# Will this change to a Trainium2 kernel pass its check?

The kernel runs 3 model parts in a row (tinystar, lstm, stablelm) on the 8 cores of one Trainium2 chip. It is written with Tile and Bass and kept as a source tree under src/, which a build step joins into one file. The check builds it, runs it in the instruction-level simulator with the race detector on, and compares the outputs with a reference. The source before the change passes.

## The change

~~~diff
--- a/src/duet.py
+++ b/src/duet.py
@@ -59,8 +59,8 @@
             (self.drive(1, high), self.own_inputs, self.columns, self.pump(3), self.drive(2, low), self.turn(2), self.decode.prepare),
             (self.product(0), self.drive(2, (2,)), self.first_rows, self.pump(2), self.drive(2, (3,)), self.turned_rows(0), self.turn(4)),
             (self.statistics, self.pump(3), self.drive(3, (0, 1, 2)), self.turn(2)),
-            (self.own_columns, self.pump(2), self.qkv(0), self.drive(3, (3,))),
-            (self.pump(2), self.qkv(1), self.product(1), self.rotate),
+            (self.own_columns, self.pump(3), self.qkv(0), self.drive(3, (3,))),
+            (self.pump(3), self.qkv(1), self.product(1), self.rotate),
             (self.queries, self.scores(0), self.pump(3), self.turned_rows(1), self.scores(1), self.rows(0, 1), self.weigh(0), self.weigh(1)),
             (self.pump(6), self.scores(2), self.scores(3), self.rows(2, 3), self.spread(0), self.spread(1), self.weigh(2), self.weigh(3),
              self.qkv(2), self.mixed(0), self.mixed(1), self.spread(2), self.spread(3), self.product(2)),
--- a/src/schedule.py
+++ b/src/schedule.py
@@ -32,7 +32,7 @@
     for slot, loads in ((0, w_q), (1, w_k), (6, (c0, *w_v))):
         for load in loads:
             load.over(slots[slot])
-    return [*first, *second[:3], w_back, w_in, h0a, h0b, b_in, w_own, *second[3:], c0, b_row, *keys[:12], *w_q, *w_k, *keys[12:],
+    return [*first, *second[:3], w_back, w_in, h0a, h0b, b_in, w_own, *second[3:], c0, b_row, *keys[:12], *w_q, *keys[12:], *w_k,
             *values[:8], *w_v, *values[8:], *w_o]
 def run(tc, ins, outs):
     nc = tc.nc
--- a/src/tinystar/layers.py
+++ b/src/tinystar/layers.py
@@ -3,16 +3,16 @@
 def run(lanes, arena, c, p, stream, exchange, ins, vectors, rows, y, tail, keys):
     gap = start.run(lanes, arena, c, p, stream, ins, vectors, (*p.rows, *rows))
     for l in range(LAYERS):
-        project.run(lanes, arena, c, p, l, stream, (1, 0)[l])
+        project.run(lanes, arena, c, p, l)
         exchange.gather(p.kvall[l][:], p.kv[:])
         if l == 0:
-            start.later(lanes, arena, c, p, ins, gap, vectors)
-        attend.run(lanes, arena, c, p, l, stream, (13, 14)[l])
+            start.later(lanes, arena, c, p, gap)
+        attend.run(lanes, arena, c, p, l, stream, (14, 16)[l])
         if l == 0:
             start.second_vectors(lanes, arena, c, p)
             lanes.nc.gpsimd.memset(p.qt[E:E + 1, :, :], 0.0)
         if l == 0:
-            ffn.run(lanes, arena, c, p, l, stream, exchange, (1, 2, 1))
+            ffn.run(lanes, arena, c, p, l, stream, exchange, (1, 1, 0))
         else:
-            ffn.run(lanes, arena, c, p, l, stream, exchange, (2, 2, 0), y, tail, lambda s: keys.turn(s, 14))
+            ffn.run(lanes, arena, c, p, l, stream, exchange, (2, 0, 0), y, tail, lambda s: keys.turn(s, 14))
 
--- a/src/tinystar/load.py
+++ b/src/tinystar/load.py
@@ -48,7 +48,7 @@
     up = view("tinystar_w_up")
     down = ins["tinystar_w_down"][l, :, :].rearrange("(b p k) n -> b p k n", p=P, k=KT)
     w_o = ins["tinystar_w_o"][l, :, :].rearrange("(u k e) n -> u e k n", u=2, e=E)
-    loads = [p.slots.load(view("tinystar_w_q"), LONG), p.slots.halves(w_o[0], w_o[1], LONG if l else RUN)]
+    loads = [p.slots.load(view("tinystar_w_q"), LONG), p.slots.halves(w_o[0], w_o[1], LONG)]
     run = RUN if l else LONG
     return loads + [p.slots.load(up[:, :, b * D:(b + 1) * D], run) for b in range(BLOCKS)] + [p.slots.load(down[b], run) for b in range(BLOCKS)]
 def loads(ins, p, l):
--- a/src/tinystar/project.py
+++ b/src/tinystar/project.py
@@ -29,7 +29,7 @@
     s.done(s.dve, arena.pairs[0])
     s.done(s.pe, p.wkv[l], arena.pairs[0])
 def queries(s, arena, p, l, w, tiles):
-    nc, counts = s.lanes.nc, []
+    nc = s.lanes.nc
     for n in range(HEADS // 2):
         out = arena.bank(2 + n)[:, 0:P]
         s.claim(s.pe, 2 + n)
@@ -45,12 +45,10 @@
                 lane.mark(nc.scalar.activation(dst, src, Act.Identity, bias=bias, scale=SCALE))
             s.give(2 + n, lane)
             s.done(lane, arena.pairs[1 + n // 2])
-        counts.append(ready)
     s.done(s.pe, p.ht, *arena.pairs[1:])
     s.done(s.dve, p.qt, p.vec[l])
     s.done(s.act, p.qt, p.vec[l])
-    return counts
-def run(lanes, arena, c, p, l, stream, loads):
+def run(lanes, arena, c, p, l):
     norm.power(lanes, c, p)
     with Section(lanes, f"project{l}") as s:
         tiles = normed(s, arena, c, p, l, G_A, B_A)
@@ -58,12 +56,10 @@
         keys_values(s, arena, p, l, tiles)
         s.done(s.pe, p.xn, c.ident)
         w = p.slots.take()
-        counts = queries(s, arena, p, l, w, tiles)
+        queries(s, arena, p, l, w, tiles)
         warm(s, arena, 1, c.ident[:], w[:, 0, 0:512], 7)
         p.slots.free(s, w)
         c.table(s, Act.Exp)
-        s.sp.wait(s.pe, counts[2])
-        stream.pump(s, loads)
         s.done(s.dve, p.ht, p.rstd)
         s.done(s.act, p.ht)
 
--- a/src/tinystar/start.py
+++ b/src/tinystar/start.py
@@ -48,13 +48,13 @@
         load.first_columns(s, arena, c, p, 0, 4, vectors)
         s.done(s.pe, arena.pairs[2], c.ident)
         s.done(s.dve, arena.pairs[2])
-    return gap
-def later(lanes, arena, c, p, ins, gap, vectors):
-    with Section(lanes, "masks") as s:
-        masks(s, arena, c, p, gap)
         load.other_vectors(s, ins, p, 0, vectors)
         load.first_vectors(s, ins, p, 1, vectors)
         load.other_vectors(s, ins, p, 1, vectors)
+    return gap
+def later(lanes, arena, c, p, gap):
+    with Section(lanes, "masks") as s:
+        masks(s, arena, c, p, gap)
         s.done(s.pe, p.mask, c.ident)
 def second_vectors(lanes, arena, c, p):
     with Section(lanes, "vectors") as s:
~~~

## Review

The change moves stream pumps, reorders keys against w_k, and moves vector loads into the start section. How does src/schedule.py build the list of stream loads, and which slot does each load overwrite?

~~~text
$ cat -n src/schedule.py | sed -n '1,52p'
1	from src.common.arena import Arena
2	from src.common.consts import Consts
3	from src.common.exchange import Exchange
4	from src.common.order import Lanes
5	from src.common.stream import RING, Stream, split
6	from src.duet import Duet
7	from src.outputs import Outputs
8	from src.lstm import load as lstm_load
9	from src.lstm import start as lstm_start
10	from src.lstm.config import STEPS
11	from src.lstm.plan import Plan as LstmPlan
12	from src.stablelm import load as stablelm_load
13	from src.stablelm.keys import Keys
14	from src.stablelm.plan import Plan as StablelmPlan
15	from src.tinystar import layers as tinystar
16	from src.tinystar import load as tinystar_load
17	from src.tinystar.plan import Plan as TinystarPlan
18	SENDS = 2 + 2 * 2 + 2 + STEPS + 1 + 1 + STEPS // 2 + 2 + 2
19	DMAS = RING + 4
20	def all_loads(ins, c, ts, ls, sl):
21	    first, second = tinystar_load.loads(ins, ts, 0), tinystar_load.loads(ins, ts, 1)
22	    keys = stablelm_load.cache(sl.raw, ins["stablelm_k_past"], lambda out, src: split(out, src, 4))
23	    values = stablelm_load.cache(sl.values, ins["stablelm_v_past"], lambda out, src: split(out, src, 4))
24	    w_q, w_k, w_v, w_o = stablelm_load.weights(ins, sl)
25	    slots = ts.slots.tensors
26	    for i, load in enumerate(values[12:]):
27	        load.over(sl.keys[i])
28	    for i, slot in ((0, 5), (2, 2), (4, 3), (6, 4)):
29	        for load in values[i:i + 2]:
30	            load.over(slots[slot])
31	    w_back, w_in, h0a, h0b, c0, b_row, b_in, w_own = lstm_load.loads(ins, c, ls)
32	    for slot, loads in ((0, w_q), (1, w_k), (6, (c0, *w_v))):
33	        for load in loads:
34	            load.over(slots[slot])
35	    return [*first, *second[:3], w_back, w_in, h0a, h0b, b_in, w_own, *second[3:], c0, b_row, *keys[:12], *w_q, *w_k, *keys[12:],
36	            *values[:8], *w_v, *values[8:], *w_o]
37	def run(tc, ins, outs):
38	    nc = tc.nc
39	    arena, lanes = Arena(nc), Lanes(tc, DMAS)
40	    ts, ls, sl = TinystarPlan(arena), LstmPlan(arena), StablelmPlan(arena)
41	    stream = Stream(lanes)
42	    def first(s, c):
43	        tinystar_load.first(s, ins, c, ts, lanes.dma())
44	    c = Consts(lanes, arena, first)
45	    outputs = Outputs(nc, outs, c.pid)
46	    stream.add(all_loads(ins, c, ts, ls, sl))
47	    keys, vectors = Keys(sl), lanes.dma()
48	    buffers = [*(t[:] for t in (*ts.kvall, *ts.htx, ts.partx, *ls.xt, *ls.state, sl.x, *sl.mixall, *sl.y2all)), *outputs.buffers()]
49	    with Exchange(tc, SENDS, buffers) as exchange:
50	        hand_over = lambda s, ready: lstm_start.turned(s, arena, c, ls, ready)
51	        tinystar.run(lanes, arena, c, ts, stream, exchange, ins, vectors, (ls.b_in, sl.bias), ls.y0, hand_over, keys)
52	        Duet(lanes, arena, c, ls, sl, keys, stream, exchange, ins, vectors).run(outputs)
~~~

What do pump, take, free and over do in src/common/stream.py?

~~~text
$ cat -n src/common/stream.py | sed -n '1,45p'
1	RING = 10
2	RUN, LONG = 512, 1536
3	def split(out, in_, n):
4	    return [(out[:, i:i + n], in_[:, i:i + n]) for i in range(0, out.shape[1], n)]
5	class Load:
6	    def __init__(self, tensor, *copies, run=None):
7	        self.tensor, self.copies, self.names, self.run = tensor, copies, [tensor.name], run
8	    def over(self, *tensors):
9	        self.names += [t.name for t in tensors]
10	        return self
11	class Slots:
12	    def __init__(self, tensors):
13	        self.tensors, self.put, self.got = tensors, 0, 0
14	    def free(self, s, *tensors):
15	        s.hand(s.pe, *tensors)
16	        for t in tensors:
17	            s.give(t.name, s.pe)
18	    def load(self, view, run=RUN):
19	        self.put += 1
20	        t = self.tensors[(self.put - 1) % len(self.tensors)]
21	        return Load(t, *split(t[:], view, 1 if run == RUN else 2), run=run)
22	    def halves(self, low, high, run=RUN):
23	        load, n = self.load(low), 1 if run == RUN else 2
24	        half = load.tensor.shape[0] // 2
25	        return Load(load.tensor, *split(load.tensor[0:half], low, n), *split(load.tensor[half:], high, n), run=run)
26	    def take(self):
27	        self.got += 1
28	        return self.tensors[(self.got - 1) % len(self.tensors)]
29	class Stream:
30	    def __init__(self, lanes):
31	        self.lanes = lanes
32	        self.rings = [lanes.dma() for i in range(RING)]
33	        self.loads, self.sent = [], 0
34	    def add(self, loads):
35	        self.loads += loads
36	    def pump(self, s, n=1):
37	        for load in self.loads[self.sent:self.sent + n]:
38	            lane = self.rings[self.sent % RING]
39	            s.sp.wait(lane, lane.n)
40	            s.claim(s.sp, *load.names)
41	            for out, in_ in load.copies:
42	                s.load(lane, out, in_, run=load.run)
43	            s.hand(lane, load.tensor)
44	            s.arrivals.setdefault(load.tensor.name, []).append((lane, lane.n))
45	            self.sent += 1
~~~

stream.py showed that pump waits for its ring lane, claims the names of the load, then hands the tensor over and appends its arrival; schedule.py showed the slots and over names. How do claim, give, hand, arrivals and wait work in src/common/order.py?

~~~text
$ cat -n src/common/order.py | sed -n '1,76p'
1	class Lane:
2	    def __init__(self, engine, sem):
3	        self.engine, self.sem, self.n, self.seen = engine, sem, 0, {}
4	    def mark(self, inst, by=1):
5	        inst.then_inc(self.sem, by)
6	        self.n += by
7	        return self.n
8	    def wait(self, other, n):
9	        if n > self.seen.get(other, 0):
10	            self.engine.wait_ge(other.sem, n)
11	            self.seen[other] = n
12	    def wait_self(self):
13	        self.wait(self, self.n)
14	class Lanes:
15	    def __init__(self, tc, dmas):
16	        nc = tc.nc
17	        self.tc, self.nc = tc, nc
18	        self.spare = [tc.alloc_semaphore(f"dma{i}") for i in range(dmas)]
19	        self.pe = Lane(nc.tensor, tc.alloc_semaphore("lane_pe"))
20	        self.act = Lane(nc.scalar, tc.alloc_semaphore("lane_act"))
21	        self.dve = Lane(nc.vector, tc.alloc_semaphore("lane_dve"))
22	        self.pool = Lane(nc.gpsimd, tc.alloc_semaphore("lane_pool"))
23	        self.sp = Lane(nc.sync, None)
24	        self.dmas = []
25	    def dma(self):
26	        lane = Lane(None, self.spare.pop(0))
27	        self.dmas.append(lane)
28	        return lane
29	class Section:
30	    def __init__(self, lanes, name):
31	        self.lanes, self.name, self.keys, self.credits, self.arrivals = lanes, name, {}, {}, {}
32	        self.ends, self.hands, self.banks = {}, [], {}
33	        self.pe, self.act, self.dve, self.pool, self.sp = lanes.pe, lanes.act, lanes.dve, lanes.pool, lanes.sp
34	    def _all(self):
35	        return [self.pe, self.act, self.dve, self.pool, self.sp, *self.lanes.dmas]
36	    def __enter__(self):
37	        for lane in self._all():
38	            lane.n, lane.seen = 0, {}
39	        self.guard = self.lanes.tc.tile_critical(name=self.name, done=self.keys)
40	        self.guard.__enter__()
41	        return self
42	    def done(self, lane, *tensors):
43	        self.banks.update({(lane, t.name): (lane.n, t) for t in tensors if t.name.startswith("banks")})
44	        self.ends.setdefault(lane, {}).update((t.name, t) for t in tensors if not t.name.startswith("banks"))
45	    def hand(self, lane, *tensors, skip=0):
46	        self.hands.append((lane, lane.n + skip, tensors))
47	    def alone(self, c, lane, *tensors):
48	        self.hand(lane, *tensors)
49	        lane.mark(lane.engine.copy(c.spark[:], c.minus_half[:]) if lane is self.act else lane.engine.engine_nop())
50	    def early(self, lane, *tensors):
51	        lane.engine.clobber_nop([lane.engine.lower_ap(t[:]) for t in tensors])
52	    def give(self, what, lane, n=None):
53	        self.credits.setdefault(what, []).append((lane, lane.n if n is None else n))
54	    def claim(self, lane, *what):
55	        for one in what:
56	            for other, n in self.credits.pop(one, ()):
57	                lane.wait(other, n)
58	    def arrived(self, lane, tensor):
59	        for dma, n in self.arrivals.get(tensor.name, ()):
60	            lane.wait(dma, n)
61	    def load(self, lane, out, in_, *tensors, engine=None, run=None):
62	        cap = {"max_dma_last_dim": run} if run else {}
63	        n = lane.mark((engine or self.lanes.nc.sync).dma_start(out=out, in_=in_, **cap), 16)
64	        if tensors:
65	            self.done(lane, *tensors)
66	        return n
67	    def __exit__(self, *args):
68	        if args[0] is None:
69	            for (lane, _), (n, bank) in self.banks.items():
70	                self.keys.setdefault((lane.sem, n), []).append(bank[:])
71	            for lane, n, tensors in self.hands:
72	                self.keys.setdefault((lane.sem, min(n, lane.n)), []).extend(t[:] for t in tensors)
73	            for lane in self._all():
74	                if lane.n:
75	                    self.keys.setdefault((lane.sem, lane.n), []).extend(t[:] for t in self.ends.get(lane, {}).values())
76	        return self.guard.__exit__(*args)
~~~

It is still open where loads are pumped in the last phase. Which row of src/duet.py pumps how many loads, and which of its steps use the keys, w_q and w_k?

~~~text
$ cat -n src/duet.py | sed -n '1,80p'
1	from src.common import norm
2	from src.common.order import Section
3	from src.common.types import Act
4	from src.common.warm import warm
5	from src.lstm import cell, project, start, steps
6	from src.stablelm import attend, heads, load, output
7	class Duet:
8	    def __init__(self, lanes, arena, c, ls, sl, keys, stream, exchange, ins, vectors):
9	        self.lanes, self.arena, self.c, self.ls, self.sl, self.stream, self.exchange = lanes, arena, c, ls, sl, stream, exchange
10	        self.keys, self.decode = keys, attend.Decode(lanes.nc, arena, c, sl)
11	        self.own, self.vectors, self.ins = lanes.dma(), vectors, ins
12	    def turn(self, n):
13	        return lambda s: self.keys.turn(s, n)
14	    def pump(self, n):
15	        return lambda s: self.stream.pump(s, n)
16	    def drive(self, i, quarters, step=(0, 1)):
17	        return lambda s: cell.drive(s, self.arena, self.c, self.ls, i, quarters, step)
18	    def second_drive(self, s):
19	        self.drive(0, range(4), (1,))(s)
20	    def columns(self, s):
21	        load.columns(s, self.arena, self.c, self.sl, 4)
22	    def warm(self, n):
23	        def piece(s):
24	            warm(s, self.arena, 5, self.c.ident[:], self.ls.w_back[:, 0, :], n)
25	            s.done(s.pe, self.c.ident)
26	        return piece
27	    def own_inputs(self, s):
28	        project.own_columns(s, self.c, self.ls, s.dve)
29	    def product(self, i):
30	        return lambda s: project.product(s, self.arena, self.c, self.ls, i, 7)
31	    def turned_rows(self, i):
32	        return lambda s: project.turned(s, self.arena, self.c, self.ls, i, 7)
33	    def first_rows(self, s):
34	        project.first_rows(s, self.arena, self.c, self.ls, 6)
35	    def statistics(self, s):
36	        heads.statistics(s, self.sl)
37	    def own_columns(self, s):
38	        load.own_input(s, self.c, self.sl, self.own)
39	    def qkv(self, part):
40	        return lambda s: heads.project(s, self.arena, self.c, self.sl, part)
41	    def rotate(self, s):
42	        heads.rotate(s, self.sl)
43	    def queries(self, s):
44	        heads.spread(s, self.arena, self.c, self.sl, self.decode)
45	    def scores(self, g):
46	        return lambda s: self.decode.scores(s, g)
47	    def rows(self, *groups):
48	        return lambda s: self.decode.rows(s, *groups)
49	    def weigh(self, g):
50	        return lambda s: self.decode.weigh(s, g)
51	    def spread(self, g):
52	        return lambda s: self.decode.spread(s, g)
53	    def mixed(self, g):
54	        return lambda s: self.decode.mix(s, g)
55	    def pieces(self):
56	        low, high = (0, 1), (2, 3)
57	        return (
58	            (self.second_drive, self.pump(3), self.drive(1, low), self.turn(4)),
59	            (self.drive(1, high), self.own_inputs, self.columns, self.pump(3), self.drive(2, low), self.turn(2), self.decode.prepare),
60	            (self.product(0), self.drive(2, (2,)), self.first_rows, self.pump(2), self.drive(2, (3,)), self.turned_rows(0), self.turn(4)),
61	            (self.statistics, self.pump(3), self.drive(3, (0, 1, 2)), self.turn(2)),
62	            (self.own_columns, self.pump(2), self.qkv(0), self.drive(3, (3,))),
63	            (self.pump(2), self.qkv(1), self.product(1), self.rotate),
64	            (self.queries, self.scores(0), self.pump(3), self.turned_rows(1), self.scores(1), self.rows(0, 1), self.weigh(0), self.weigh(1)),
65	            (self.pump(6), self.scores(2), self.scores(3), self.rows(2, 3), self.spread(0), self.spread(1), self.weigh(2), self.weigh(3),
66	             self.qkv(2), self.mixed(0), self.mixed(1), self.spread(2), self.spread(3), self.product(2)),
67	        )
68	    def sends(self):
69	        ls, sl, gather = self.ls, self.sl, self.exchange.gather
70	        rows = lambda i: lambda: self.outputs.rows(self.exchange, ls, i)
71	        tokens, store = lambda: self.outputs.tokens(self.exchange, ls), self.outputs
72	        return ((), (), (lambda: gather(sl.x[:], ls.first[:]),), (), (rows(0),), (), (rows(1), lambda: store.store_rows(0)), (tokens,))
73	    def run(self, outputs):
74	        self.outputs = outputs
75	        lanes, arena, c, ls, sl = self.lanes, self.arena, self.c, self.ls, self.sl
76	        start.send_inputs(ls, self.exchange)
77	        with Section(lanes, "start_state") as s:
78	            start.start_state(s, arena, c, ls)
79	            c.table(s, Act.Exp)
80	            load.small(s, self.ins, sl, self.vectors)
~~~

schedule.py line 21 takes the first loads from src/tinystar/load.py. How many loads does each layer give, in which slot order, and which lanes do first_vectors and other_vectors use?

~~~text
$ cat -n src/tinystar/load.py | sed -n '1,55p'
1	import concourse.bass as bass
2	from src.common.stream import LONG, RUN, Load
3	from src.common.types import P, Alu
4	from src.tinystar.config import B_A, B_KV, B_M, B_Q, B_UP, BLOCKS, D, E, G_A, G_M, HEADS, KT, SCALE
5	def first(s, ins, c, p, lane):
6	    view = ins["tinystar_x"].rearrange("(i c) d -> i c d", c=8)[:, bass.ds(c.pid, 1), :]
7	    return s.load(lane, p.tokens[:], view.rearrange("i c d -> i (c d)"), p.tokens)
8	def key_value_weights(ins, p, l):
9	    view = lambda name: ins[name][l, :, :].rearrange("(p k) n -> p k n", k=KT)
10	    return Load(p.wkv[l], (p.wkv[l][:, :, 0:E], view("tinystar_w_k")), (p.wkv[l][:, :, E:P], view("tinystar_w_v")))
11	def first_vectors(s, ins, p, l, lane, engine=None):
12	    load = lambda out, in_: s.load(lane, out, in_, engine=engine)
13	    for at, name in ((G_A, "g_a"), (B_A, "b_a")):
14	        load(p.vec16[l][:, at:at + KT], ins["tinystar_" + name][l, :].rearrange("(p k) -> p k", k=KT))
15	    heads = ins["tinystar_b_q"][l, :].rearrange("(h e) -> h e", e=E)
16	    for h, name in enumerate(("b_k", "b_v")):
17	        cols = slice(h * E, (h + 1) * E)
18	        load(p.vrows[l][0:HEADS, cols], heads)
19	        load(p.vrows[l][HEADS:HEADS + 1, cols], ins["tinystar_" + name][l:l + 1, :])
20	    s.done(lane, p.vrows[l], p.vec16[l])
21	def other_vectors(s, ins, p, l, lane):
22	    load = lambda out, in_: s.load(lane, out, in_)
23	    for at, name in ((G_M, "g_m"), (B_M, "b_m")):
24	        load(p.other16[l][:, at - G_M:at - G_M + KT], ins["tinystar_" + name][l, :].rearrange("(p k) -> p k", k=KT))
25	    up = ins["tinystar_b_up"][l, :].rearrange("(b p k) -> p b k", p=P, k=KT)
26	    load(p.other16[l][:, B_UP - G_M:].rearrange("p (b k) -> p b k", k=KT), up)
27	    for h, name in enumerate(("b_o", "b_down")):
28	        load(p.rows[l][0:1, h * D:(h + 1) * D], ins["tinystar_" + name][l:l + 1, :])
29	    s.done(lane, p.rows[l], p.other16[l])
30	def first_columns(s, arena, c, p, l, bank, lane):
31	    nc = s.lanes.nc
32	    n = HEADS + 1
33	    ps = arena.bank16(bank)[:, 0:n]
34	    s.pe.wait(lane, lane.n)
35	    k = s.pe.mark(nc.tensor.transpose(ps, p.vrows[l][:], c.ident[0:n, 0:n]))
36	    s.done(s.pe, p.vrows[l])
37	    s.dve.wait(lane, lane.n)
38	    s.dve.mark(nc.vector.tensor_copy(p.vec[l][:, 0:G_M], p.vec16[l][:]))
39	    s.dve.wait(s.pe, k)
40	    s.dve.mark(nc.vector.tensor_scalar(p.vec[l][:, B_Q:B_KV], ps[:, 0:HEADS], SCALE, None, Alu.mult))
41	    s.dve.mark(nc.vector.tensor_copy(p.vec[l][:, B_KV:B_KV + 1], ps[:, HEADS:n]))
42	    s.done(s.dve, p.vec[l], p.vec16[l])
43	def other_columns(s, p, l):
44	    s.dve.mark(s.lanes.nc.vector.tensor_copy(p.vec[l][:, G_M:B_Q], p.other16[l][:]))
45	    s.done(s.dve, p.vec[l], p.other16[l])
46	def blocks(ins, p, l):
47	    view = lambda name: ins[name][l, :, :].rearrange("(p k) n -> p k n", k=KT)
48	    up = view("tinystar_w_up")
49	    down = ins["tinystar_w_down"][l, :, :].rearrange("(b p k) n -> b p k n", p=P, k=KT)
50	    w_o = ins["tinystar_w_o"][l, :, :].rearrange("(u k e) n -> u e k n", u=2, e=E)
51	    loads = [p.slots.load(view("tinystar_w_q"), LONG), p.slots.halves(w_o[0], w_o[1], LONG if l else RUN)]
52	    run = RUN if l else LONG
53	    return loads + [p.slots.load(up[:, :, b * D:(b + 1) * D], run) for b in range(BLOCKS)] + [p.slots.load(down[b], run) for b in range(BLOCKS)]
54	def loads(ins, p, l):
55	    return [key_value_weights(ins, p, l), *blocks(ins, p, l)]
~~~

The change moves three calls that load vectors into the start section. What does src/tinystar/start.py do around them, and how many loads does it pump?

~~~text
$ cat -n src/tinystar/start.py | sed -n '1,67p'
1	from src.common import moves, norm
2	from src.common.order import Section
3	from src.common.types import F32, P, Alu
4	from src.common.warm import warm
5	from src.tinystar import load
6	from src.tinystar.config import E, EPS, NEG, PARTS, ROWS
7	def gaps(nc, gap):
8	    for g in range(P // ROWS):
9	        nc.gpsimd.iota(gap[ROWS * g:ROWS * (g + 1), :], [[-128, 2], [-1, 8], [-8, 16]], base=0, channel_multiplier=8,
10	                       allow_small_or_imprecise_dtypes=True)
11	def rows_beyond(s, p):
12	    nc = s.lanes.nc
13	    s.dve.mark(nc.vector.memset(p.qt[E:P, :, :], 0.0))
14	    s.dve.mark(nc.vector.memset(p.kt[E:P, :, :], 1.0))
15	    s.dve.mark(nc.vector.memset(p.vt[:, :, E:], 1.0))
16	    s.done(s.dve, p.qt, p.kt, p.vt)
17	def masks(s, arena, c, p, gap):
18	    nc = s.lanes.nc
19	    s.dve.mark(nc.vector.tensor_scalar(gap[:], gap[:], c.core[:, 0:1], 0.0, Alu.add, Alu.is_ge))
20	    s.dve.wait_self()
21	    n = s.dve.mark(nc.vector.tensor_scalar(p.mask[:], gap[:], 1.0, -NEG, Alu.subtract, Alu.mult))
22	    s.pe.wait(s.dve, n)
23	    ps = arena.bank16(6)[:, 0:2 * P]
24	    n = moves.turn(s, c, ps, [p.mask[:, j * P:(j + 1) * P] for j in range(2)])
25	    moves.copy_after(s, s.act, p.maskt[:].rearrange("p j n -> p (j n)"), ps, (s.pe, n))
26	    s.done(s.dve, gap, p.mask, c.core)
27	    s.done(s.act, p.maskt, arena.pairs[3])
28	    s.done(s.pe, arena.pairs[3])
29	def run(lanes, arena, c, p, stream, ins, vectors, rows):
30	    nc = lanes.nc
31	    gap = arena.region("act", skip=36 * 1024).take("gap", [P, 2 * P], F32)
32	    gaps(nc, gap)
33	    for t in rows:
34	        nc.gpsimd.memset(t[:], 0.0)
35	    with Section(lanes, "start") as s:
36	        load.first_vectors(s, ins, p, 0, vectors, nc.scalar)
37	        stream.pump(s, 2)
38	        c.load_core(s)
39	        rows_beyond(s, p)
40	        s.pe.wait(s.dve, s.dve.n - 2)
41	        warm(s, arena, 0, c.ident[E:P, :], p.qt[E:P, 0, :], 8)
42	        s.done(s.pe, p.qt)
43	        norm.stats(s, [p.tokens[:, part] for part in PARTS], p, EPS)
44	        for part, x in zip(PARTS, p.x):
45	            moves.copy(s, s.act, x[:], p.tokens[:, part])
46	        s.done(s.act, p.tokens, *p.x)
47	        s.done(s.dve, p.tokens)
48	        load.first_columns(s, arena, c, p, 0, 4, vectors)
49	        s.done(s.pe, arena.pairs[2], c.ident)
50	        s.done(s.dve, arena.pairs[2])
51	    return gap
52	def later(lanes, arena, c, p, ins, gap, vectors):
53	    with Section(lanes, "masks") as s:
54	        masks(s, arena, c, p, gap)
55	        load.other_vectors(s, ins, p, 0, vectors)
56	        load.first_vectors(s, ins, p, 1, vectors)
57	        load.other_vectors(s, ins, p, 1, vectors)
58	        s.done(s.pe, p.mask, c.ident)
59	def second_vectors(lanes, arena, c, p):
60	    with Section(lanes, "vectors") as s:
61	        load.other_columns(s, p, 0)
62	        load.other_columns(s, p, 1)
63	        load.first_columns(s, arena, c, p, 1, 5, Arrived())
64	        s.done(s.pe, arena.pairs[2], c.ident)
65	        s.done(s.dve, arena.pairs[2])
66	class Arrived:
67	    n = 0
~~~

start.py lines 36 to 48 issue layer 0 vectors from nc.scalar and wait for that lane, and the change adds loads on that lane; hazards: mixed increments on the vectors lane, pump order against slot frees, keys[12:] before w_k. What does src/tinystar/attend.py do with stream?

~~~text
$ cat -n src/tinystar/attend.py | sed -n '90,168p'
90	        if new:
91	            self.claim(bank)
92	        for i, j in enumerate(unit):
93	            for m in range(first, 4):
94	                at = (i * (4 - first) + m - first) * P
95	                last = nc.tensor.matmul(self.arena.bank(bank)[:, m * P:m * P + E + 1], lhsT=p.pt[n % 4][:, at:at + P], rhs=p.vt[:, j, 0:E + 1],
96	                                        start=new and i == 0, stop=j == 0 and m == 3, skip_group_check=True)
97	        self.mixed[g, unit] = s.pe.mark(last)
98	    def divide(self, g):
99	        s, nc, p = self.s, self.nc, self.p
100	        ps = self.arena.bank(6 + g % 2).rearrange("p (m n) -> p m n", n=P)
101	        s.dve.wait(s.pe, self.mixed[g, UNITS[-1]])
102	        s.dve.mark(nc.vector.reciprocal(p.inv[:], ps[:, :, E]))
103	        s.dve.wait_self()
104	        if g:
105	            s.dve.wait(s.pe, self.back[g - 1])
106	        self.divided[g] = s.dve.mark(nc.vector.tensor_tensor(p.quotient[:], ps[:, :, 0:E], p.inv[:].unsqueeze(2).to_broadcast([P, 4, E]), Alu.mult))
107	        self.readers[6 + g % 2] = (s.dve, self.divided[g])
108	    def settle(self, g):
109	        s, nc, p = self.s, self.nc, self.p
110	        ps = self.arena.bank16(3)[0:E, 0:4 * P]
111	        out, ident = ps.rearrange("p (h m i) -> p m h i", h=PER, i=ROWS), self.c.ident[:].rearrange("p (h i) -> p h i", i=ROWS)
112	        self.claim(3)
113	        s.pe.wait(s.dve, self.divided[g])
114	        for m in range(4):
115	            last = nc.tensor.transpose(out[:, m], p.quotient[:, m, :], ident)
116	        self.back[g] = s.pe.mark(last)
117	        heads = [upper(4 * g + h) for h in range(PER)]
118	        for u in sorted({u for u, _ in heads}):
119	            h0, n = [u for u, _ in heads].index(u), sum(v == u for v, _ in heads)
120	            k = heads[h0][1]
121	            src = ps[:, h0 * P:(h0 + n) * P].rearrange("p (h i) -> p h i", i=P)
122	            self.readers[3] = (s.dve, moves.copy_after(s, s.dve, p.mix[u * E:(u + 1) * E, k:k + n, :], src, (s.pe, self.back[g])))
123	    def finish(self):
124	        s, p, (b01, b23, b45, b67) = self.s, self.p, self.arena.pairs
125	        s.done(s.pe, p.qt, p.kt, p.kvall[self.l], p.vrow, p.vt, p.top, p.mask, p.maskt, p.quotient, self.c.ident, *p.pt, b01, b23, b45, b67)
126	        s.done(s.act, p.vt, p.qt, *p.pt, b23, b45)
127	        s.done(s.dve, p.mix, p.top, p.inv, p.quotient, b01, b23, b67)
128	def run(lanes, arena, c, p, l, stream, loads):
129	    with Section(lanes, f"attend{l}") as s:
130	        a = Attend(s, arena, c, p, l)
131	        a.score(0, 3)
132	        s.sp.wait(s.pe, a.scored[0, 3])
133	        stream.pump(s, loads)
134	        a.top(0, 3)
135	        a.keys()
136	        a.score(0, 2)
137	        a.top(0, 2)
138	        warm(s, arena, 4, c.ident[:], p.qt[:, 0, :], 2)
139	        a.base(0, [3])
140	        score, top = (lambda g, m: (lambda: a.score(g, m),)), (lambda g, m: (lambda: a.top(g, m),))
141	        both = lambda g, m: score(g, m) + top(g, m)
142	        base = lambda g, *tiles: (lambda: a.base(g, tiles),)
143	        behind = {
144	            (0, 0): (a.values, *both(0, 1), *score(1, 3)), (0, 1): (*both(0, 0), *top(1, 3)), (0, 2): (*base(0, 0), *both(1, 1)),
145	            (0, 3): both(1, 2), (0, 4): (*base(1, 3), *both(1, 0)), (0, 5): both(2, 3),
146	            (1, 0): both(2, 1), (1, 1): both(2, 2), (1, 2): (lambda: a.settle(0), *both(2, 0)), (1, 3): base(2, 3),
147	            (1, 4): base(2, 0, 1, 2), (2, 2): (lambda: a.settle(1),)}
148	        before = {(0, 1): base(0, 2), (0, 2): base(0, 1), (1, 1): base(1, 0, 1, 2)}
149	        last = None
150	        for g in range(GROUPS):
151	            for u, unit in enumerate(UNITS):
152	                for do in before.get((g, u), ()):
153	                    do()
154	                a.turn(g, unit)
155	                a.weigh(g, unit)
156	                if g and u == 0:
157	                    a.mix(*last)
158	                    a.divide(g - 1)
159	                for do in behind.get((g, u), ()):
160	                    do()
161	                if u:
162	                    a.mix(*last)
163	                last = (g, unit)
164	        a.mix(*last)
165	        a.divide(GROUPS - 1)
166	        warm(s, arena, 0, c.ident[:], p.qt[:, 0, :], 3)
167	        a.settle(GROUPS - 1)
168	        a.finish()
~~~

Lines 14 to 28 of src/tinystar/load.py showed eleven vector loads a layer, all put on the lane that is passed. Where does src/tinystar/ffn.py pump with its three counts, and which slots does it take and free?

~~~text
$ cat -n src/tinystar/ffn.py | sed -n '30,109p'
30	    s.hand(s.dve, *p.x)
31	    return counts
32	def statistics(s, arena, c, p, rhs):
33	    awake = lambda n: warm(s, arena, 0, c.ident[:], rhs, n)
34	    awake(6)
35	    s.pe.wait(s.dve, s.dve.n)
36	    awake(4)
37	    norm.finish_stats(s, p, EPS)
38	    s.pe.wait(s.dve, s.dve.n)
39	    awake(3)
40	def up(s, arena, p, l, weights, side, counts):
41	    nc, ht = s.lanes.nc, (p.ht, p.htx[l])[side]
42	    for g, bank in enumerate(UP_BANKS[3 * side:3 * side + 3]):
43	        if side and g:
44	            s.pe.wait(s.act, counts[0, 4 * g - 1])
45	        for t in range(4 * g, 4 * g + 4):
46	            i, w = t % 4, weights[t // 6][:, :, t % 6::6]
47	            for k in range(KT):
48	                last = nc.tensor.matmul(arena.bank(bank)[:, i * P:(i + 1) * P], lhsT=w[:, k, :], rhs=ht[:, k, :], start=k == 0, stop=k == KT - 1)
49	        n = s.pe.mark(last)
50	        if side and g:
51	            p.slots.free(s, weights[g - 1])
52	        s.act.wait(s.pe, n)
53	        for t in range(4 * g, 4 * g + 4):
54	            i = t % 4
55	            counts[side, t] = s.act.mark(nc.scalar.activation(p.hid[:, side, t, :], arena.bank(bank)[:, i * P:(i + 1) * P], Act.Gelu_apprx_tanh,
56	                                                              bias=p.vec[l][:, B_UP + t:B_UP + t + 1]))
57	def others(s, arena, p, weights, counts):
58	    for h, (cols, lane) in enumerate(zip(PARTS, (s.act, s.dve))):
59	        out = arena.bank(6 + h)[:, 0:cols.stop - cols.start]
60	        n = s.pe.mark(chain(s, out, p.hid[:, 1], weights, cols, lambda k: s.pe.wait(s.act, counts[1, k]), True))
61	        moves.copy_after(s, lane, p.part[:, cols], out, (s.pe, n))
62	        s.hand(lane, p.part)
63	def run(lanes, arena, c, p, l, stream, exchange, loads, y=None, tail=None, beside=None):
64	    pairs = arena.pairs
65	    with Section(lanes, f"out{l}") as s:
66	        c.table(s, Act.Gelu_apprx_tanh)
67	        w_o = p.slots.take()
68	        residual(s, arena, p, [own(s, arena, c, p, l, p.mix, [w_o], 0, h) for h in range(2)])
69	        statistics(s, arena, c, p, w_o[:, 0, 0:512])
70	        p.slots.free(s, w_o)
71	        stream.pump(s, loads[0])
72	        s.done(s.pe, p.mix, p.rows[l], c.ones, pairs[1], c.ident)
73	    norm.power(lanes, c, p)
74	    ups, downs = ([p.slots.take() for _ in range(BLOCKS)] for _ in range(2))
75	    with Section(lanes, f"norm{l}") as s:
76	        normed(s, arena, c, p, l, G_M, B_M)
77	        warm(s, arena, 0, c.ident[:], ups[0][:, 0, 0:512], 4)
78	        for lane in (s.dve, s.act):
79	            s.alone(c, lane, p.ht)
80	        s.done(s.dve, p.mv, p.rstd, p.xn, p.vec[l], *p.x, pairs[3])
81	        s.done(s.act, p.vec[l], pairs[3], c.spark, c.minus_half)
82	        s.done(s.pe, p.xn, c.ident, pairs[3], ups[0])
83	    exchange.to_peer(p.htx[l][:], p.ht[:])
84	    with Section(lanes, f"up{l}") as s:
85	        if beside:
86	            beside(s)
87	        counts = {}
88	        up(s, arena, p, l, ups, 0, counts)
89	        own(s, arena, c, p, l, p.hid[:, 0], downs, D, 1, lambda k: s.pe.wait(s.act, counts[0, k]), False)
90	        up(s, arena, p, l, ups, 1, counts)
91	        s.hand(s.act, p.hid)
92	        others(s, arena, p, downs, counts)
93	        s.done(s.pe, p.ht, p.htx[l], *downs, p.hid, p.rows[l], c.ones, *pairs)
94	        s.done(s.act, p.vec[l], pairs[0], pairs[2], pairs[3])
95	        s.done(s.dve, pairs[3])
96	        stream.pump(s, loads[1])
97	    exchange.to_peer(p.partx[:], p.part[:])
98	    with Section(lanes, f"down{l}") as s:
99	        own(s, arena, c, p, l, p.hid[:, 0], downs, D, 0, stop=False)
100	        warm(s, arena, 0, c.ident[:], downs[1][:, 0, 0:512], 4)
101	        ends = [s.pe.mark(lanes.nc.tensor.matmul(arena.bank(2 + h)[:, 0:part.stop - part.start], lhsT=c.ident[:], rhs=p.partx[:, part], start=False,
102	                                                 stop=True)) for h, part in enumerate(PARTS)]
103	        sums = residual(s, arena, p, ends, y)
104	        if tail:
105	            tail(s, sums)
106	        else:
107	            statistics(s, arena, c, p, downs[1][:, 0, 0:512])
108	        p.slots.free(s, *downs)
109	        stream.pump(s, loads[2])
~~~

c.load_core stands ahead of first_columns at start.py line 38. Does src/common/consts.py issue it on the sync queue, and does it make the sync engine wait for anything?

~~~text
$ cat -n src/common/consts.py | sed -n '1,35p'
1	import concourse.bass as bass
2	from src.common.order import Section
3	from src.common.types import BF16, F32, P, Act, Alu
4	class Consts:
5	    def __init__(self, lanes, arena, first):
6	        nc = lanes.nc
7	        region = arena.region("const")
8	        self.ident = region.take("ident", [P, P], BF16)
9	        self.ones = region.take("ones", [P, 2 * P], BF16)
10	        self.core = region.take("core_col", [P, 1], F32)
11	        self.minus_half = region.take("minus_half", [P, 1], F32)
12	        ident32 = self.ident32 = region.take("ident32", [P, P], F32)
13	        self.count = count = region.take("count8", [P, 8], F32)
14	        self.pid = nc.partition_id()
15	        self.spark = region.take("spark", [P, 1], F32)
16	        self.loaded = lanes.dma()
17	        with Section(lanes, "consts") as s:
18	            first(s, self)
19	            s.pool.mark(nc.gpsimd.iota(count[:], [[1, 8]], base=0, channel_multiplier=0, allow_small_or_imprecise_dtypes=True))
20	            n = s.pool.mark(nc.gpsimd.memset(ident32[:], 0.0))
21	            s.pool.wait(s.pool, n)
22	            made = s.pool.mark(nc.gpsimd.affine_select(ident32[:], ident32[:], [[-1, P]], Alu.not_equal, 1.0, base=0, channel_multiplier=1))
23	            s.dve.mark(nc.vector.memset(self.ones[:], 1.0))
24	            n = s.dve.mark(nc.vector.memset(self.minus_half[:], -0.5))
25	            s.act.wait(s.dve, n)
26	            self.table(s, Act.Exp)
27	            s.dve.wait(s.pool, made)
28	            s.dve.mark(nc.vector.tensor_copy(self.ident[:], ident32[:]))
29	            s.done(s.pool, count, ident32)
30	            s.done(s.dve, self.ident, self.ones, self.minus_half, ident32)
31	    def load_core(self, s):
32	        return s.load(self.loaded, self.core[:], self.count[:, bass.ds(self.pid, 1)], self.core, self.count)
33	    def table(self, s, function):
34	        s.act.mark(s.lanes.nc.scalar.activation(self.spark[:], self.minus_half[:], function))
35	        s.done(s.act, self.spark, self.minus_half)
~~~

consts.py line 32 issues the core column on its own lane; attend.py pumps at line 133, ffn.py at 71, 96 and 109. The duet rows pump 3, 3, 2, 3, 2, 2, 3 and 6 before the change. Which names do the loads of src/stablelm/load.py carry for keys, values and weights?

~~~text
$ cat -n src/stablelm/load.py | sed -n '1,42p'
1	import concourse.bass as bass
2	from src.common.stream import Load, split
3	from src.common.types import P, Alu
4	from src.stablelm.config import CHUNK, E, GROUPS, KT, OWN, PER
5	def small(s, ins, p, lane):
6	    act = s.lanes.nc.scalar
7	    for n, name in enumerate(("stablelm_g_a", "stablelm_b_a")):
8	        s.load(lane, p.rows[n * KT:(n + 1) * KT, :], ins[name].rearrange("(r p) -> r p", p=P), engine=act)
9	    for n, name in enumerate(("stablelm_b_q", "stablelm_b_k", "stablelm_b_v")):
10	        s.load(lane, p.bias[0:1, n * OWN:(n + 1) * OWN], ins[name].rearrange("(o n) -> o n", o=1), engine=act)
11	    for n, name in enumerate(("stablelm_cos", "stablelm_cos", "stablelm_sin", "stablelm_sin")):
12	        s.load(lane, p.cs16[:, n, :], ins[name][0:1, :].partition_broadcast(P).rearrange("p o n -> p (o n)"), engine=act)
13	    s.done(lane, p.rows, p.bias, p.cs16)
14	def columns(s, arena, c, p, bank):
15	    nc, n = s.lanes.nc, 2 * KT
16	    ps = arena.bank16(bank)[:, 0:n]
17	    k = s.pe.mark(nc.tensor.transpose(ps, p.rows[:], c.ident[0:n, 0:n]))
18	    s.dve.mark(nc.vector.tensor_copy(p.cs[:], p.cs16[:]))
19	    for h in range(2):
20	        rows = slice(h * E, (h + 1) * E)
21	        s.dve.mark(nc.vector.tensor_copy(p.stack[rows, :], c.ident[rows, rows]))
22	    s.dve.mark(nc.vector.memset(p.quarter[:], 0.0))
23	    s.dve.wait_self()
24	    s.dve.mark(nc.vector.tensor_scalar(p.cs[:, 2, :], p.cs[:, 2, :], -1.0, None, Alu.mult))
25	    for g in range(GROUPS):
26	        rows = slice(g * PER, (g + 1) * PER)
27	        s.dve.mark(nc.vector.tensor_copy(p.place[rows, :], c.ident[rows, rows]))
28	        s.dve.mark(nc.vector.memset(p.quarter[rows, g:g + 1], 1.0))
29	    s.dve.wait(s.pe, k)
30	    s.dve.mark(nc.vector.tensor_copy(p.vec[:], ps))
31	    s.done(s.pe, p.rows, arena.pairs[bank // 2])
32	    s.done(s.dve, p.vec, p.cs, p.cs16, p.stack, p.place, p.quarter, c.ident, arena.pairs[bank // 2])
33	def cache(tensors, src, copies):
34	    view = lambda b: src[b:b + CHUNK].rearrange("b h (hi lo) e -> (h hi) b (lo e)", lo=4)
35	    return [Load(t, *copies(t[:], view(CHUNK * i))) for i, t in enumerate(tensors)]
36	def weights(ins, p):
37	    view = lambda name, ks: ins["stablelm_w_" + name].rearrange("(k p) n -> p k n", p=P)[:, ks]
38	    halves = (slice(0, KT // 2), slice(KT // 2, KT))
39	    return [[Load(t, *split(t[:, ks], view(name, ks), 4)) for ks in halves] for t, name in zip((*p.w, p.w_o), "qkvo")]
40	def own_input(s, c, p, lane):
41	    src = p.x[:].rearrange("b (q r) n -> b q (r n)", r=2)[:, bass.ds(c.pid % 4, 1), :]
42	    s.load(lane, p.xown[:], src.rearrange("b q n -> b (q n)"), p.xown, p.x)
~~~

schedule.py lines 32 to 36 and the duet rows fix the new order of w_k, keys and values. The sync engine in start must be shown free of waits on PE or DVE. Which lines over src make the sync lane wait, so that one could order the moved loads behind first_columns?

~~~text
$ grep -rnE '\.sp\b|nc\.sync' src
src/duet.py:121:            s.sp.wait(s.dve, s.dve.n)
src/outputs.py:16:        self.nc.sync.dma_start(out=self.outs[0].rearrange("(i c) d -> i c d", c=8), in_=self.y0[:, :, :], max_dma_last_dim=512,
src/outputs.py:22:            self.nc.sync.dma_start(out=rows, in_=self.y1[i][:, :, k * P:(k + 1) * P], cond=self.pid < 1)
src/outputs.py:25:        self.nc.sync.dma_start(out=self.outs[2][rows, :], in_=y2[rows].rearrange("b r n -> b (r n)"), cond=self.pid < 1)
src/tinystar/project.py:65:        s.sp.wait(s.pe, counts[2])
src/tinystar/attend.py:132:        s.sp.wait(s.pe, a.scored[0, 3])
src/common/stream.py:39:            s.sp.wait(lane, lane.n)
src/common/stream.py:40:            s.claim(s.sp, *load.names)
src/common/order.py:23:        self.sp = Lane(nc.sync, None)
src/common/order.py:33:        self.pe, self.act, self.dve, self.pool, self.sp = lanes.pe, lanes.act, lanes.dve, lanes.pool, lanes.sp
src/common/order.py:35:        return [self.pe, self.act, self.dve, self.pool, self.sp, *self.lanes.dmas]
src/common/order.py:63:        n = lane.mark((engine or self.lanes.nc.sync).dma_start(out=out, in_=in_, **cap), 16)
src/lstm/steps.py:23:        s.sp.wait(s.dve, s.dve.n)
~~~

The grep over src gave the sync waits that src writes; in the start section those are the ones of stream.py lines 39 and 40. The remaining question is whether the changed kernel passes, given the unordered increments on the vectors lane.

## Verdict

1. The change moves the three load calls of start.py lines 55 to 57 from section masks into section start, behind first_columns; it also shifts pumps and puts keys[12:] ahead of w_k.
2. Before, section start put on the vectors lane the six loads of load.py lines 14 to 19, issued by nc.scalar: 6 x 16 = 96. PE (line 34) and DVE (line 37) wait for 96, and the lane got no other increment in that section.
3. Now nc.sync issues more loads on that lane in the same section. Ahead of them on sync stand two pumps and load_core (start.py 37, 38). The pumps wait for fresh rings at count 0, so order.py line 9 emits no wait; claims find no credits. Nothing holds sync until 96 is reached or waited for.
4. Thus sync increments can fill the count of 96 while scalar's loads are in flight: a semaphore race, with stale vec16 and vrows as the consequence. This weighs most, and it should fire.
5. Pumps: up1 ends at 36 sent instead of 38; duet rows regain two, and rows 5 to 7 end as before. w_k arrives in row 1, ahead of qkv(1) in row 5; keys[12:15] stay in row 0, keys[15] in row 1. w_o of layer 0 comes in attend0, ahead of out0. The detector's exact rule was not read.

Forecast: semaphore race.

## The check

~~~text
tile_stack_tinystar_lstm_stablelm.py: 35 modules, 1676 lines
E   concourse.bass_interp.WorkerRaceCondition: Worker process crashed during simulation: 1 (exit code 1), 2 (exit code 1), 3 (exit code 1), 4 (exit code 1), 5 (exit code 1), 6 (exit code 1), 7 (exit code 1), 8 (exit code 1)
E   Worker 1 raised bass_rust.SemaphoreRace: DVE (I-347) waits for semaphore $113 dma12 >= 96, which can be met by Activation (I-312) (incremented it to 16), Activation (I-313) (incremented it to 32), Activation (I-314) (incremented it to 48), Activation (I-315) (incremented it to 64), Activation (I-316) (incremented it to 80), Activation (I-317) (incremented it to 96) and also by Activation (I-317) (incremented it to 96), SP (I-351) (incremented it to 112), SP (I-352) (incremented it to 128), SP (I-353) (incremented it to 144), SP (I-354) (incremented it to 160), SP (I-355) (incremented it to 176): on hardware the wait may pass after either.
E   (The other workers' errors are in this exception's `raised`, and on stderr.)
1 failed
~~~

## Finding the cause

The run stopped with SemaphoreRace on dma12 >= 96, which can be met by six Activation increments, or by the last of them (I-317) and five SP increments up to 176. This patch is to find out whether a sync wait for the first six loads, ahead of the moved loads, leaves one way to meet the count.

The message names DVE instruction I-347, waiting for dma12 >= 96, which Activation I-312 to I-317 raise to 96 and SP I-351 to I-355 raise on to 176. The six are the loads of first_vectors for layer 0 (load.py lines 14 to 19, issued by nc.scalar at start.py line 36), 6 x 16 = 96; the wait is load.py line 37. The change moved other_vectors and first_vectors of layer 1 from later into section start, onto the same vectors lane but issued by nc.sync. No section boundary separates the two groups any longer, and sync has no wait of its own for the lane, so its transfers may finish while those of scalar are in flight. The moved line load.other_vectors(s, ins, p, 0, vectors) set it off.

~~~diff
--- a/src/tinystar/start.py
+++ b/src/tinystar/start.py
@@ -48,6 +48,7 @@
         load.first_columns(s, arena, c, p, 0, 4, vectors)
         s.done(s.pe, arena.pairs[2], c.ident)
         s.done(s.dve, arena.pairs[2])
+        s.sp.wait(vectors, vectors.n)
         load.other_vectors(s, ins, p, 0, vectors)
         load.first_vectors(s, ins, p, 1, vectors)
         load.other_vectors(s, ins, p, 1, vectors)
~~~

The sync engine issues the moved loads after the vectors lane has reached 96, as stream.py line 39 does for its rings, so the waits of PE and DVE can be met by the six scalar loads alone. The kernel likely builds, runs without a race and matches the reference.

~~~text
tile_stack_tinystar_lstm_stablelm.py: 35 modules, 1677 lines
Relative error of output 0 in the simulator: 4.565e-03
Relative error of output 1 in the simulator: 4.891e-03
Relative error of output 2 in the simulator: 5.973e-03
1 passed
~~~

## Why

In section start, first_vectors puts six loads from nc.scalar on the vectors lane, 6 x 16 = 96, and load.py lines 34 and 37 make PE and DVE wait for 96. The change moved other_vectors and layer 1's first_vectors from section masks into section start, on the same lane, issued by nc.sync with no sync wait for that lane. The check raised SemaphoreRace: DVE's wait for dma12 >= 96 could be met by six Activation increments, or by the last of them and five from SP. Adding only s.sp.wait(vectors, vectors.n) ahead of the moved loads made the check pass, with the rest of the change in place.

To carry away: the check passed where the sync loads on the vectors lane stood in a later section or behind a sync wait for 96, and failed where they had neither.

Read before the verdict: src/schedule.py:1-52, src/common/stream.py:1-45, src/common/order.py:1-76, src/duet.py:1-80, src/tinystar/load.py:1-55, src/tinystar/start.py:1-67, src/tinystar/attend.py:90-168, src/tinystar/ffn.py:30-109, src/common/consts.py:1-35, src/stablelm/load.py:1-42.
